# Will this change to a Trainium2 kernel pass its check?

The kernel runs 3 model parts in a row (qformer, siglip, santa) on the 8 cores of one Trainium2 chip. It is written with Tile and Bass and kept as a source tree under src/, which a build step joins into one file. The check builds it, runs it in the instruction-level simulator with the race detector on, and compares the outputs with a reference. The source before the change passes.

## The change

~~~diff
--- a/src/common/order.py
+++ b/src/common/order.py
@@ -53,6 +53,9 @@
         for line, n in marks:
             more = [whole(t) for t in tensors if id(t) not in self.fixed]
             self.done.setdefault((self.lines[line], n), []).extend(more)
+    def tail(self, *engines):
+        for engine in engines:
+            self.mark(engine, self.engines[engine].nop())
     def rest(self, *tensors):
         self.keep([*self.count.items()], *tensors)
     def banks(self, marks, *numbers):
--- a/src/qformer/layer.py
+++ b/src/qformer/layer.py
@@ -30,14 +30,14 @@
         s.keep([marks[2]], plan.q_a, plan.q_b, plan.k_a, plan.k_b)
         s.keep([marks[2]], plan.v, plan.p, plan.pT)
         s.rest(plan.cols_self, *plan.soft.tensors, consts.eye, consts.ones)
+        s.tail("act", "dve")
     wires.push("mix1", lambda rank: [(half_mates(rank), plan.all1[:, rank // 2, :], plan.mix1[:, :])], 4)
 KEYS = range(0, 3), range(3, 11)
 KEYS_BANK = 2
 def source_rows(kit, plan, stream):
     with section(kit, "source_rows") as s:
-        touched = touch(s, 3, plan.w_o[:, 5, 0:384])
         started = close.residual(s, FIRST, plan.b_o, plan.x)
-        pace(s, 4, 5)
+        touch(s, 3, plan.w_o[:, 5, 0:384])
         tiles = (0, 2, "act"), (1, 3, "dve"), (2, 4, "act"), (3, 0, "dve")
         out = [source.turn(s, plan, *tiles[0])]
         gate = s.gate(("pe", s.count["pe"]))
@@ -76,6 +76,7 @@
         s.keep([paired, *projected], plan.all1)
         s.rest(plan.thirds, plan.xn, plan.w_o, plan.w_ck, plan.w_cv, plan.w_2, plan.memT)
         s.rest(plan.cols_a, *plan.stats.tensors, kit.consts.eye, kit.consts.power)
+        s.tail("act", "dve")
     for name in ("keys a", "keys b"):
         wires.swap(name, source.swap(plan, name))
 SCORES = (4, 0, 6)
@@ -123,6 +124,7 @@
         s.banks([mixed[1]], VALUES[1])
         s.keep([marks[2]], plan.cv, *plan.cpT)
         s.rest(plan.cols_a)
+        s.tail("act", "dve")
     wires.push("mix2", lambda rank: [(half_mates(rank), plan.all2[:, rank // 2, :], plan.mix2[:, :])], 4)
 def feed_forward(kit, plan, wires, stream, pack):
     consts, rows, sums, banks, spots = kit.consts, (0, 1), (4, 7), (5, 6), (0, 1)
@@ -163,6 +165,7 @@
         s.rest(pack.cols, plan.cols_c, *plan.stats.tensors, consts.eye, consts.power, consts.eye4, consts.ones, consts.ones4)
         s.keep([summed[1]], plan.hid_rows, plan.b_up)
         s.banks(normed[2:3], 2)
+        s.tail("act", "dve")
     wires.post("parts", [scatter(plan.parts[:, :], plan.part[:, :], "R (S r) n -> S (R r) n")])
 def hand_over(kit, plan, wires, stream, next_plan):
     consts = kit.consts
@@ -193,6 +196,7 @@
         s.banks([done], 0, 5, 6)
         s.rest(plan.rows, plan.wide, plan.y0, plan.g_m, plan.b_m, *plan.stats.tensors[:4])
         s.rest(consts.fold, consts.eye, consts.power)
+        s.tail("dve")
     wires.post("xn0", [gather(plan.all_xn0T[:, :, :], plan.xn0T[:, :], ROWS)])
     with section(kit, "behind_xn0") as s:
         gate = s.gate(delay=LEAVE)
--- a/src/santa/layer.py
+++ b/src/santa/layer.py
@@ -27,6 +27,7 @@
         s.keep([far], plan.own, plan.far)
         s.rest(received, plan.hT, plan.w, plan.b, pack.cols)
         s.rest(kit.consts.ones)
+        s.tail("dve")
     wires.post("qkv", [scatter(plan.received[:, :, :], plan.sent[:, :], "R (S b) n -> S b R n")])
 def attend(kit, plan, wires, stream):
     stream.batch("w_o of santa", kit.lines.opened + 1)
@@ -48,6 +49,7 @@
         s.banks(last[1:], 2)
         s.rest(plan.received, plan.q, plan.k, plan.k_row, plan.kT, plan.v, plan.p, plan.pT)
         s.rest(*plan.soft.tensors, kit.consts.eye)
+        s.tail("dve")
     wires.post("mix", [gather(plan.all_mix[:, :, :], plan.mix[:, :], ROWS)])
 def finish(kit, plan, wires, x):
     with section(kit, "santa_close") as s:
--- a/src/siglip/attention.py
+++ b/src/siglip/attention.py
@@ -65,10 +65,8 @@
     first = chain(s, wide, pairs(1, slice(c.HEAD, c.HEAD + 128)), turned[2:4], start=False)
     mixed = first, chain(s, thin, pairs(1, slice(c.HEAD + 128, 3 * c.HEAD)))
     return turned, exps, mixed
-def send_copies(s, plan, mixed):
-    kit = s.kit
-    copies = lambda tensor: tensor[:, :, :].rearrange("p (c i) n -> p c (i n)", i=2)
-    mix = lambda bank, n: kit.f32(bank)[:n, 0:256].unsqueeze(1).to_broadcast([n, 4, 256])
-    a = add_col(s, "dve", copies(plan.mix_a), mix(2, 128), plan.b_mix[0][:, :], mixed[:1])
-    return a, add_col(s, "act", copies(plan.mix_b), mix(3, c.THIN), plan.b_mix[1][:, :], mixed[1:])
+def finish(s, plan, mixed):
+    flat = lambda tensor: tensor[:, :, :].rearrange("p t n -> p (t n)")
+    a = add_col(s, "dve", flat(plan.mix_a), s.kit.f32(2)[:, 0:256], plan.b_mix[0][:, :], mixed[:1])
+    return a, add_col(s, "act", flat(plan.mix_b), s.kit.f32(3)[: c.THIN, 0:256], plan.b_mix[1][:, :], mixed[1:])
 
--- a/src/siglip/layer.py
+++ b/src/siglip/layer.py
@@ -1,5 +1,6 @@
 from src.common.exchange import gather, scatter
 from src.common.matmul import pace, preload, touch
+from src.common.mesh import half_mates
 from src.common.order import LEAVE, section
 from src.santa import config as after
 from src.santa import project
@@ -15,7 +16,7 @@
         touch(s, 0, plan.w_in[:, 0, 0, :])
         q_out, k_out, v_done, scored, gathered = attention.project(s, plan, received)
         turned, exps, mixed = attention.attend(s, plan, scored, v_done)
-        evacuated = attention.send_copies(s, plan, mixed)
+        evacuated = attention.finish(s, plan, mixed)
         s.keep(evacuated[:1], plan.mix_a)
         s.keep(evacuated[1:], plan.mix_b)
         for n, bank in ((0, 1), (2, 5), (3, 6)):
@@ -28,8 +29,13 @@
         s.rest(plan.xT, plan.w_in, plan.w_qkv, plan.pack.cols, plan.q, plan.k, plan.v, plan.p, plan.pT)
         s.rest(plan.b_heads, *plan.b_mix, *plan.soft.tensors)
         s.rest(kit.consts.eye)
-    thin = scatter(plan.all_b[:, :], plan.mix_b[:, :, :], "R i S n -> S (R i) n")
-    wires.post("mix3", [scatter(plan.all_a[:, :, :], plan.mix_a[:, :, :], "R p S n -> S p R n"), thin])
+        s.tail("act", "dve")
+    def sends(rank):
+        thin = plan.all_b[rank * c.THIN : (rank + 1) * c.THIN, :]
+        for t in range(2):
+            yield half_mates(t), plan.all_a[:, rank, :], plan.mix_a[:, t, :]
+            yield half_mates(t), thin, plan.mix_b[:, t, :]
+    wires.push("mix3", sends, 8)
 def feed_forward(kit, plan, wires, stream, all_y0):
     rows, sums, banks, spots = (5, 6, 7), (3, 4, 2), (0, 6, 1), (7, 5, 0)
     stream.batch("v of santa", kit.lines.opened + 1)
@@ -66,6 +72,7 @@
         s.rest(plan.x1, plan.xn, plan.hmT, plan.hid, plan.hid_rows, plan.b_up, plan.all_a, plan.all_b, plan.w_o, plan.w_thin, plan.w_up)
         s.rest(plan.w_down_a, plan.w_down_b, all_y0, plan.x, plan.b_o, plan.b_down, plan.pack.cols, *plan.stats.tensors)
         s.rest(kit.consts.eye, kit.consts.power, kit.consts.eye4, kit.consts.ones, kit.consts.ones4, kit.consts.zeros)
+        s.tail("act", "dve")
     wires.post("parts3", [scatter(plan.parts[:, :], plan.part[:, :], "R (S r) n -> S (R r) n")])
 def hand_over(kit, plan, wires, stream, next_plan):
     with section(kit, "siglip_fold") as s:
@@ -85,6 +92,7 @@
         s.banks([done], 5)
         s.rest(plan.y1, plan.wide, next_plan.w_kv, *plan.stats.tensors[:4])
         s.rest(kit.consts.fold, kit.consts.eye, kit.consts.power)
+        s.tail("act", "dve")
     wires.post("xn3", [gather(plan.all_xn3T[:, :, :], plan.xn3T[:, :], "R p n -> S p R n")])
     with section(kit, "siglip_widen") as s:
         s.keep([fold.widen(s, plan)], plan.y1_wide, plan.y1)
--- a/src/siglip/plan.py
+++ b/src/siglip/plan.py
@@ -26,7 +26,7 @@
             **lay("act", {"hid_rows": bf(128, c.HIDDEN)}),
             **lay("kv", {"s_xn": bf(128, c.DIM), "hmT": bf(128, c.TILES, c.HALF), "s_hid": bf(128, c.HIDDEN_TILES, c.HALF)}),
             **lay("row", {"x": bf(128, c.ONCE), "x1": bf(128, c.DIM), "wide": bf(16, c.DIM)}),
-            **lay("wire", {"s_mix_a": bf(128, 8, c.HALF), "s_mix_b": bf(c.THIN, 8, c.HALF), "s_all_a": bf(128, 8, c.HALF),
+            **lay("wire", {"s_mix_a": bf(128, 2, c.HALF), "s_mix_b": bf(c.THIN, 2, c.HALF), "s_all_a": bf(128, 8, c.HALF),
                            "s_all_b": bf(128, c.HALF), "s_part": bf(128, c.DIM), "s_parts": bf(128, c.DIM)}, at=22080),
             **lay("wire", {"xn3T": bf(128, 16 * c.TILES), "all_xn3T": bf(128, 8, 16 * c.TILES), "x2_cols": bf(128, 256),
                            "y1_wide": bf(16, 2048), "y1": bf(32, c.DIM)}),
~~~

## Review

The diff adds a method tail to the class in src/common/order.py, which marks a nop on each named engine, and calls it as the last statement of many sections. How do mark, count, keep, rest and the section's end work, and what does a mark after rest change for later waits?

~~~text
$ cat -n src/common/order.py | sed -n '1,80p'
1	from contextlib import contextmanager
2	ENGINES = ("pe", "act", "dve", "pool")
3	RING = 8
4	LEAVE = 2400
5	VECTORS = 3
6	class Lines:
7	    def __init__(self, tc):
8	        names = [*ENGINES, *(f"load{k}" for k in range(RING)), *(f"vec{k}" for k in range(VECTORS))]
9	        self.semaphores = {name: tc.alloc_semaphore(name) for name in names}
10	        self.gate, self.opened = tc.alloc_semaphore("gate"), 0
11	def whole(tensor):
12	    return tensor[tuple(slice(None) for _ in tensor.shape)]
13	class Section:
14	    def __init__(self, kit, lines, done):
15	        self.kit, self.lines, self.done = kit, lines, done
16	        self.count, self.reached, self.first, self.fixed = {}, {}, None, {}
17	        self.engines = {"pe": kit.pe, "act": kit.act, "dve": kit.dve, "pool": kit.pool, "sp": kit.sp}
18	    def mark(self, line, ins, by=1):
19	        ins.then_inc(self.lines[line], by)
20	        self.count[line] = self.count.get(line, 0) + by
21	        self.first = self.first or (line, self.count[line])
22	        return line, self.count[line]
23	    def wait(self, engine, *marks):
24	        for mark in marks:
25	            line, n = mark
26	            if self.reached.get((engine, line), 0) < n:
27	                self.engines[engine].wait_ge(self.lines[line], n)
28	                self.reached[engine, line] = n
29	    def op(self, engine, after, call, *args, **kwargs):
30	        self.wait(engine, *after)
31	        return self.mark(engine, call(*args, **kwargs))
32	    def early(self, engine, *tensors, cols=None):
33	        for tensor in tensors:
34	            spot = tensor[(slice(0, 1),) * len(tensor.shape)]
35	            if engine == "act":
36	                zeros, more = self.kit.consts.zeros, {} if cols is None else {"bias": cols[0:1, :]}
37	                func = self.kit.ACT.Copy if cols is None else self.kit.ACT.Identity
38	                mark = self.op("act", (), self.kit.act.activation, spot, zeros[0:1, 0:1], func, **more)
39	                self.keep([mark], zeros)
40	            else:
41	                mark = self.op(engine, (), self.engines[engine].memset, spot, 0.0)
42	        self.wait(engine, mark)
43	    def gate(self, *marks, delay=0):
44	        self.wait("pool", *marks)
45	        lines = self.kit.lines
46	        self.kit.pool.nop(**({"cycle_cnt": delay} if delay else {})).then_inc(lines.gate, 1)
47	        lines.opened += 1
48	        return lines.opened
49	    def keep(self, marks, *tensors):
50	        for t in tensors:
51	            if id(t) in self.kit.fixed:
52	                self.fixed[id(t)] = t
53	        for line, n in marks:
54	            more = [whole(t) for t in tensors if id(t) not in self.fixed]
55	            self.done.setdefault((self.lines[line], n), []).extend(more)
56	    def rest(self, *tensors):
57	        self.keep([*self.count.items()], *tensors)
58	    def banks(self, marks, *numbers):
59	        self.keep(marks, *(self.kit.arena.banks[k] for k in numbers))
60	@contextmanager
61	def section(kit, name):
62	    done = {}
63	    with kit.tc.tile_critical(name=name, done=done):
64	        s = Section(kit, kit.lines.semaphores, done)
65	        yield s
66	        s.rest()
67	        if s.fixed:
68	            line, n = s.first
69	            done.setdefault((s.lines[line], n), []).extend(whole(t) for t in s.fixed.values())
~~~

Section.mark adds to count and to the semaphore, and rest at lines 56-57 and 66 files every final count in done; line 69 files fixed tensors at the first mark. How does tile_critical in the libraries consume done, and what must its counts be?

~~~text
$ grep -rnE 'tile_critical|done' lib/concourse
(library or docs, not printed)
~~~

The hits in lib/concourse/tile_rust.pyi at lines 849-854 are the signature of tile_critical, whose done maps a semaphore and count to a list of accesses. What does its text say of an access under several counts, of semaphores at the section's end, and of instructions left after the last count?

~~~text
$ cat -n lib/concourse/tile_rust.pyi | sed -n '820,899p'
(library or docs, not printed)
~~~

From the hunk at the attend part of src/siglip/layer.py, whose post becomes a push with 8 as its last argument and targets from half_mates: which waits and tensors do the section, the sends and the readers of all_a and all_b use?

~~~text
$ cat -n src/siglip/layer.py | sed -n '1,80p'
1	from src.common.exchange import gather, scatter
2	from src.common.matmul import pace, preload, touch
3	from src.common.order import LEAVE, section
4	from src.santa import config as after
5	from src.santa import project
6	from src.siglip import attention, close, fold, mlp, weights
7	from src.siglip import config as c
8	def attend(kit, plan, wires, received):
9	    with section(kit, "siglip_attention") as s:
10	        s.early("act", plan.xT[:, 5, :], cols=plan.b_mix[0][:, :])
11	        s.early("dve", plan.xT)
12	        added = weights.add(s, plan)
13	        pace(s, 6, 0)
14	        s.wait("pe", added)
15	        touch(s, 0, plan.w_in[:, 0, 0, :])
16	        q_out, k_out, v_done, scored, gathered = attention.project(s, plan, received)
17	        turned, exps, mixed = attention.attend(s, plan, scored, v_done)
18	        evacuated = attention.send_copies(s, plan, mixed)
19	        s.keep(evacuated[:1], plan.mix_a)
20	        s.keep(evacuated[1:], plan.mix_b)
21	        for n, bank in ((0, 1), (2, 5), (3, 6)):
22	            s.banks([turned[n]], bank)
23	        s.banks(k_out[1:], 4)
24	        s.banks([evacuated[0]], 2)
25	        s.banks([evacuated[1]], 3)
26	        s.banks([exps[3]], 7, 0)
27	        s.keep([*gathered, *k_out], received)
28	        s.rest(plan.xT, plan.w_in, plan.w_qkv, plan.pack.cols, plan.q, plan.k, plan.v, plan.p, plan.pT)
29	        s.rest(plan.b_heads, *plan.b_mix, *plan.soft.tensors)
30	        s.rest(kit.consts.eye)
31	    thin = scatter(plan.all_b[:, :], plan.mix_b[:, :, :], "R i S n -> S (R i) n")
32	    wires.post("mix3", [scatter(plan.all_a[:, :, :], plan.mix_a[:, :, :], "R p S n -> S p R n"), thin])
33	def feed_forward(kit, plan, wires, stream, all_y0):
34	    rows, sums, banks, spots = (5, 6, 7), (3, 4, 2), (0, 6, 1), (7, 5, 0)
35	    stream.batch("v of santa", kit.lines.opened + 1)
36	    with section(kit, "siglip_feed_forward") as s:
37	        s.gate(delay=LEAVE)
38	        preload(s, kit.ACT.Gelu_apprx_tanh)
39	        picked = close.pick(s, plan, all_y0)
40	        close.residual(s, plan, rows, picked, lambda: pace(s, 1, 1))
41	        touch(s, 1, plan.w_thin[:, 0:384])
42	        pace(s, 6, 1)
43	        def fill():
44	            mlp.start(s, plan, sums)
45	            mlp.bias(s, plan, 0, banks[0])
46	            pace(s, 4, 1)
47	        close.first(s, plan, 1)
48	        projected = close.project(s, plan, rows)
49	        kept, normed = close.norm(s, plan, rows, (1, 7, 5), projected, fill)
50	        mlp.bias(s, plan, 1, banks[1])
51	        hid = [mlp.up(s, plan, 0, banks[0], each=normed), mlp.up(s, plan, 1, banks[1])]
52	        mlp.residual(s, plan, sums, kept)
53	        mlp.bias(s, plan, 2, banks[2])
54	        turned = [mlp.turn(s, plan, 0, spots[0], hid[0])]
55	        hid.append(mlp.up(s, plan, 2, banks[2]))
56	        turned.append(mlp.turn(s, plan, 1, spots[1], hid[1]))
57	        for m in range(c.HIDDEN_TILES):
58	            if m == 4:
59	                turned.append(mlp.turn(s, plan, 2, spots[2], hid[2]))
60	            summed = mlp.down(s, plan, m, sums, turned[m // 4])
61	        out = mlp.finish(s, plan, sums, summed)
62	        s.keep(out, plan.part)
63	        for mark, bank in zip(out, sums):
64	            s.banks([mark], bank)
65	        s.banks([*hid, *turned], *banks, *spots)
66	        s.rest(plan.x1, plan.xn, plan.hmT, plan.hid, plan.hid_rows, plan.b_up, plan.all_a, plan.all_b, plan.w_o, plan.w_thin, plan.w_up)
67	        s.rest(plan.w_down_a, plan.w_down_b, all_y0, plan.x, plan.b_o, plan.b_down, plan.pack.cols, *plan.stats.tensors)
68	        s.rest(kit.consts.eye, kit.consts.power, kit.consts.eye4, kit.consts.ones, kit.consts.ones4, kit.consts.zeros)
69	    wires.post("parts3", [scatter(plan.parts[:, :], plan.part[:, :], "R (S r) n -> S (R r) n")])
70	def hand_over(kit, plan, wires, stream, next_plan):
71	    with section(kit, "siglip_fold") as s:
72	        preload(s, kit.ACT.Exp)
73	        s.early("act", plan.y1)
74	        s.early("dve", plan.stats.tensors[0], plan.wide, plan.xn3T)
75	        weights = project.turn_kv(s, next_plan, 0)
76	        pace(s, 2, 1)
77	        summed, seen, rows = fold.rows(s, plan, (3, 4, 2))
78	        s.keep(summed[2:], plan.parts)
79	        pace(s, 5, 1)
80	        done = fold.hand_over(s, plan, 5, after.EPS, seen, rows)
~~~

From the names push, post and half_mates in the diff: where are they defined, and who else uses them?

~~~text
$ grep -rnE 'half_mates|def (push|post|swap|touch|pace|preload|add_col|residual|turn|scatter|gather)|\.push\(|\.tail\(|THIN|fixed|send_copies|mix_cols|remote' src
src/schedule.py:85:    kit.fixed = {id(t) for t in kit.consts.read_only}
src/common/norm.py:39:def turn_once(s, stats, root, normed, part, bank, out, columns=lambda t: slice(t * 128, (t + 1) * 128)):
src/common/kit.py:17:        self.fixed = set()
src/common/mesh.py:4:def half_mates(rank):
src/common/order.py:16:        self.count, self.reached, self.first, self.fixed = {}, {}, None, {}
src/common/order.py:51:            if id(t) in self.kit.fixed:
src/common/order.py:52:                self.fixed[id(t)] = t
src/common/order.py:54:            more = [whole(t) for t in tensors if id(t) not in self.fixed]
src/common/order.py:67:        if s.fixed:
src/common/order.py:69:            done.setdefault((s.lines[line], n), []).extend(whole(t) for t in s.fixed.values())
src/common/vectors.py:35:    def turn(self, s, bank, engine):
src/common/matmul.py:27:def add_col(s, engine, out, in_, col, after=(), scale=None):
src/common/matmul.py:34:def preload(s, func, after=()):
src/common/matmul.py:38:    if s.kit.fixed:
src/common/matmul.py:48:def touch(s, bank, weights):
src/common/matmul.py:52:def pace(s, rounds, bank):
src/common/exchange.py:14:    def post(self, name, sends):
src/common/exchange.py:18:            total += self.cc.remote_dma_broadcast_einops(dst, src, remote_sem=self.slots[name], **form)
src/common/exchange.py:20:    def push(self, name, sends, senders):
src/common/exchange.py:32:            self.cc.remote_dma_fused(transfers)
src/common/exchange.py:34:    def swap(self, name, sends):
src/common/exchange.py:38:                self.cc.remote_dma(dst, src, remote_sem=self.slots[name], **route)
src/common/exchange.py:46:                self.cc.remote_dma(dst, src, remote_sem=slot, **self.route(arm.logical, arm.logical - rank))
src/common/exchange.py:64:def gather(dst, src, pattern, **sizes):
src/common/exchange.py:66:def scatter(dst, src, pattern, **sizes):
src/qformer/selfattn.py:8:def turn(s, plan):
src/qformer/cross.py:32:def turn(s, plan, h, banks, shared):
src/qformer/layer.py:3:from src.common.mesh import half_mates
src/qformer/layer.py:33:    wires.push("mix1", lambda rank: [(half_mates(rank), plan.all1[:, rank // 2, :], plan.mix1[:, :])], 4)
src/qformer/layer.py:126:    wires.push("mix2", lambda rank: [(half_mates(rank), plan.all2[:, rank // 2, :], plan.mix2[:, :])], 4)
src/qformer/source.py:5:def turn(s, plan, m, bank, engine):
src/qformer/source.py:9:def turn_rest(s, plan, m, bank, engine):
src/qformer/source.py:28:def turn_back(s, plan, bank, after):
src/qformer/source.py:38:def swap(plan, name):
src/qformer/mlp.py:7:def residual(s, plan, banks):
src/qformer/mlp.py:18:def turn(s, plan, i, bank, hid):
src/qformer/close.py:7:def residual(s, banks, bias, x):
src/qformer/close.py:10:def residual_turned(s, banks, bias, turned):
src/qformer/close.py:15:def turn_back(s, out, turned, eye, i):
src/qformer/plan.py:84:    def posts(self):
(71 lines in all)
~~~

The stub left open what done promises. src/siglip/layer.py lines 19-32 show mix_a and mix_b kept at evacuated; grep puts push at src/common/exchange.py line 20. Hazards: push arrival counts, wrong half mates, shared wire bytes, a touch bank losing its guard in source_rows, and tail marks. What do post and push send, await and count?

~~~text
$ cat -n src/common/exchange.py | sed -n '1,75p'
1	from concourse import bass, mybir
2	from concourse.libnrt import PhysicalAddress, get_dma_mask_from_physical, logical_to_physical_core_id
3	from src.common.mesh import CORES
4	GROUP = [list(range(CORES))]
5	NODE = 128
6	DIE, ALL_ENGINES = 4, 0xFFFF
7	class Exchange:
8	    def __init__(self, kit, posts):
9	        self.kit, self.posts = kit, posts
10	        shared = [ap for aps in posts.values() for ap in aps]
11	        self.context = kit.tc.collective(replica_groups=GROUP, shared_outs=shared, sems=len(posts))
12	        self.cc = self.context.__enter__()
13	        self.slots = dict(zip(posts, self.cc.sems, strict=True))
14	    def post(self, name, sends):
15	        total = 0
16	        for kind, dst, src, pattern, sizes in sends:
17	            form = {kind: pattern, "sizes": sizes}
18	            total += self.cc.remote_dma_broadcast_einops(dst, src, remote_sem=self.slots[name], **form)
19	        self.cc.wait_inc(self.slots[name], total, acquire=list(self.posts[name]))
20	    def push(self, name, sends, senders):
21	        slot = self.slots[name]
22	        for arm in self.kit.tc.SwitchCoreId([mybir.EngineType.Pool], n=NODE):
23	            rank, transfers = arm.logical % CORES, []
24	            far = self.route(arm.logical, arm.logical ^ DIE)["dma_engine_mask"]
25	            for mask, other in ((ALL_ENGINES & ~far, 0), (far, DIE)):
26	                pieces = []
27	                for ranks, dst, src in sends(rank):
28	                    there = [self.route(arm.logical, arm.logical - rank + r) for r in ranks if (r ^ rank) & DIE == other]
29	                    to = [bass.Dst(dst, rid=way["routing_id"], pnc=way["pid"], write_sem=slot.sem) for way in there]
30	                    pieces += [([src], [one]) for one in to]
31	                transfers.append(bass.RemoteDMATransfer(dma_engine_mask=mask, pieces=pieces))
32	            self.cc.remote_dma_fused(transfers)
33	        self.cc.wait_inc(slot, senders * bin(far).count("1"), acquire=list(self.posts[name]))
34	    def swap(self, name, sends):
35	        for arm in self.kit.tc.SwitchCoreId([mybir.EngineType.Pool], n=NODE):
36	            route = self.route(arm.logical, arm.logical ^ 1)
37	            for dst, src in sends:
38	                self.cc.remote_dma(dst, src, remote_sem=self.slots[name], **route)
39	            total = len(sends) * engines(route)
40	        self.cc.wait_inc(self.slots[name], total, acquire=list(self.posts[name]))
41	    def to_first(self, name, sends):
42	        slot = self.slots[name]
43	        for arm in self.kit.tc.SwitchCoreId([mybir.EngineType.Pool], n=NODE):
44	            rank = arm.logical % CORES
45	            for dst, src in sends(rank):
46	                self.cc.remote_dma(dst, src, remote_sem=slot, **self.route(arm.logical, arm.logical - rank))
47	            if rank == 0:
48	                total = sum(len(sends(r)) * engines(self.route(r, 0)) for r in range(CORES))
49	                self.cc.wait_inc(slot, total, acquire=list(self.posts[name]))
50	    def store_on_first(self, dst, src):
51	        for arm in self.kit.tc.SwitchCoreId([mybir.EngineType.SP], n=NODE):
52	            if arm.logical % CORES == 0:
53	                self.kit.sp.dma_start(dst, src)
54	    @staticmethod
55	    def route(here, there):
56	        source, target = logical_to_physical_core_id(here), logical_to_physical_core_id(there)
57	        address = PhysicalAddress.from_phys(target)
58	        mask = get_dma_mask_from_physical(source, target)
59	        return {"pid": address.pnc, "routing_id": address.rid, "dma_engine_mask": mask}
60	    def close(self):
61	        self.context.__exit__(None, None, None)
62	def engines(route):
63	    return bin(route["dma_engine_mask"]).count("1")
64	def gather(dst, src, pattern, **sizes):
65	    return "repeat", dst, src, pattern, sizes
66	def scatter(dst, src, pattern, **sizes):
67	    return "rearrange", dst, src, pattern, sizes
~~~

Push at src/common/exchange.py lines 27-33 gives every piece the same write_sem and awaits senders times the bits of far. mix3 yields an a and a b piece to each mate. How does remote_dma_fused count write_sem over two pieces to one core?

~~~text
$ grep -rnE 'remote_dma_fused|write_sem|RemoteDMATransfer|pieces' lib/concourse
(library or docs, not printed)
~~~

Those hits gave lib/concourse/kernels/custom_comms/operand.py, which builds a RemoteDMATransfer, but not the count rule. What do the pages in docs say of remote_dma_fused and of write_sem increments by piece or engine?

~~~text
$ grep -rnE 'fused|write_sem|[Pp]ieces|half_mates|done=' docs
(library or docs, not printed)
~~~

The docs grep pointed to docs/trainium-docs/programming-models/02-tile.md lines 118-160; there, a tile listed at more than one key of done= counts as done once each of those keys has been reached, and values count from the section's entry. It gave no push count rule. Which promises must the final count keep, and what order does a marked nop at the end supply?

~~~text
$ cat -n docs/trainium-docs/programming-models/02-tile.md | sed -n '134,176p'
(library or docs, not printed)
~~~

02-tile.md lines 157 and 168 put the previous section's count before later increments (those from other cores aside, line 174), demand exact totals, and make listed values true only if tiles are finished. Tail's nop adds an unlinked increment behind an act or dve operation. Does a nop run on the sequencer or behind the datapath, and where is remote_dma_fused described?

~~~text
$ grep -rnE 'def nop|def remote_dma_fused|class RemoteDMATransfer|class Dst|[Nn][Oo][Pp]s? .*(sequencer|in order|drain|engine|datapath|pipeline|wait)|(sequencer|in order|drain|datapath|pipeline).* [Nn][Oo][Pp]' lib/concourse
(library or docs, not printed)
~~~

The grep left the nop question open: its stub is lib/concourse/bass_primitives_rust.pyi line 174, and remote_dma_fused stands at tile.py line 1141 and bass_core_rust.pyi line 275. On what does a nop execute, and does its increment wait for the work ahead of it?

~~~text
$ cat -n lib/concourse/bass_primitives_rust.pyi | sed -n '160,215p'
(library or docs, not printed)
~~~

The stub at lines 174-191 did not say where a nop executes; it lists a drain-then-increment helper and a nop-then-increment helper apart. The fused count rule also stays unread. Do the pages in docs let a nop's semaphore increment pass an unfinished operation of its engine?

~~~text
$ grep -rnE 'nop\(|\b[Nn]ops?\b|NOP.*semaphore|semaphore.*NOP|increments? .*(overtake|before the earlier|in flight|out of order)|[Ss]emaphore race' docs
(library or docs, not printed)
~~~

The docs answered: docs/trainium-docs/memories/02-psum.md lines 210-214 class nop as a sequencer instruction whose increment waits for dispatch of earlier work, not for its completion, except under forced strict ordering. The rule for write_sem in remote_dma_fused, half_mates, placements at 22080, the moved touch and the readers of all_a and all_b stay unread. Does the check report the semaphore race that tail opens?

## Verdict

1. tail (order.py) marks a nop on act or dve, the same semaphore that the section's operations increment.
2. Before, Section.op attached each such increment to an operation, which adds it at completion (02-psum.md line 214). A nop adds it once earlier work is dispatched, so it can pass the last operation.
3. In siglip_attention the evacuations in finish carry the late dve and act marks. They are kept for mix_a and mix_b (layer.py 19-20), freed banks 2 and 3 (24-25), and rest files the counts at 28-30. Nothing in tail waits for them. The nop can supply the count in place of the evacuation, so a wait for that count can be met by either increment, and the send likely reads unfinished bytes.
4. Section totals stay exact: order.py 66 calls rest after tail, so the nop's count is listed in done. This closes the total count, not step 3.
5. mix3 now pushes an a and a b piece to each mate, and exchange.py 33 awaits 8 times the far engines. Whether write_sem rises per piece is open.
6. Also open: half_mates, the smaller mix_a and mix_b at 22080, who reads all_a and all_b, and, in source_rows, the touch moved behind residual and the dropped pace(s, 4, 5).
7. The nop weighs most: nothing in tail orders its increment behind that of the engine's last operation. Semaphore race.

Forecast: semaphore race.

## The check

~~~text
tile_stack_qformer_siglip_santa.py: 41 modules, 2021 lines
E   concourse.bass_interp.WorkerRaceCondition: Worker process crashed during simulation: 1 (exit code 1), 2 (exit code 1), 3 (exit code 1), 4 (exit code 1), 5 (exit code 1), 6 (exit code 1), 7 (exit code 1), 8 (exit code 1)
E   Worker 1 raised bass_rust.SemaphoreRace: Pool (I-6285) waits for semaphore $102 act >= 10, which can be met by Activation (I-296) (incremented it to 1), Activation (I-415) (incremented it to 2), Activation (I-417) (incremented it to 3), Activation (I-469) (incremented it to 4), Activation (I-471) (incremented it to 5), Activation (I-473) (incremented it to 6), Activation (I-475) (incremented it to 7), Activation (I-477) (incremented it to 8), Activation (I-504) (incremented it to 9), Activation (I-519) (incremented it to 10) and also by Activation (I-296) (incremented it to 1), Activation (I-415) (incremented it to 2), Activation (I-417) (incremented it to 3), Activation (I-469) (incremented it to 4), Activation (I-471) (incremented it to 5), Activation (I-473) (incremented it to 6), Activation (I-475) (incremented it to 7), Activation (I-477) (incremented it to 8), Activation (I-504) (incremented it to 9), Activation (I-520) (incremented it to 11): on hardware the wait may pass after either.
E   (The other workers' errors are in this exception's `raised`, and on stderr.)
1 failed
~~~

## Finding the cause

The check confirms the race: Pool's wait for act at 10 can be met by I-519 or by I-520. Where in check.log do I-519, I-520 or I-6285 get a line of src/ or an instruction kind?

~~~text
$ grep -rnE 'I-(519|520|6285)\b.{0,200}|src/[a-z/]+\.py:[0-9]+|order.py' check.log
29:bass_rust.SemaphoreRace: Pool (I-6279) waits for semaphore $102 act >= 10, which can be met by Activation (I-296) (incremented it to 1), Activation (I-415) (incremented it to 2), Activation (I-417) (incremented it to 3), Activation (I-469) (incremented it to 4), Activation (I-471) (incremented it to 5), Activation (
43:bass_rust.SemaphoreRace: Pool (I-6276) waits for semaphore $102 act >= 10, which can be met by Activation (I-296) (incremented it to 1), Activation (I-415) (incremented it to 2), Activation (I-417) (incremented it to 3), Activation (I-469) (incremented it to 4), Activation (I-471) (incremented it to 5), Activation (
57:bass_rust.SemaphoreRace: Pool (I-6273) waits for semaphore $102 act >= 10, which can be met by Activation (I-296) (incremented it to 1), Activation (I-415) (incremented it to 2), Activation (I-417) (incremented it to 3), Activation (I-469) (incremented it to 4), Activation (I-471) (incremented it to 5), Activation (
71:bass_rust.SemaphoreRace: Pool (I-6288) waits for semaphore $102 act >= 10, which can be met by Activation (I-296) (incremented it to 1), Activation (I-415) (incremented it to 2), Activation (I-417) (incremented it to 3), Activation (I-469) (incremented it to 4), Activation (I-471) (incremented it to 5), Activation (
85:bass_rust.SemaphoreRace: Pool (I-6285) waits for semaphore $102 act >= 10, which can be met by Activation (I-296) (incremented it to 1), Activation (I-415) (incremented it to 2), Activation (I-417) (incremented it to 3), Activation (I-469) (incremented it to 4), Activation (I-471) (incremented it to 5), Activation (
99:bass_rust.SemaphoreRace: Pool (I-6282) waits for semaphore $102 act >= 10, which can be met by Activation (I-296) (incremented it to 1), Activation (I-415) (incremented it to 2), Activation (I-417) (incremented it to 3), Activation (I-469) (incremented it to 4), Activation (I-471) (incremented it to 5), Activation (
113:bass_rust.SemaphoreRace: Pool (I-6291) waits for semaphore $102 act >= 10, which can be met by Activation (I-296) (incremented it to 1), Activation (I-415) (incremented it to 2), Activation (I-417) (incremented it to 3), Activation (I-469) (incremented it to 4), Activation (I-471) (incremented it to 5), Activation 
127:bass_rust.SemaphoreRace: Pool (I-6294) waits for semaphore $102 act >= 10, which can be met by Activation (I-296) (incremented it to 1), Activation (I-415) (incremented it to 2), Activation (I-417) (incremented it to 3), Activation (I-469) (incremented it to 4), Activation (I-471) (incremented it to 5), Activation 
142:E   Worker 1 raised bass_rust.SemaphoreRace: Pool (I-6285) waits for semaphore $102 act >= 10, which can be met by Activation (I-296) (incremented it to 1), Activation (I-415) (incremented it to 2), Activation (I-417) (incremented it to 3), Activation (I-469) (incremented it to 4), Activation (I-471) (incremented i
~~~

That output lacks such a line; the first tail call is in src/qformer/layer.py. Separately, the touch that moved behind residual in source_rows is open: where are tail's names and the pieces of source_rows used in src/qformer?

~~~text
$ grep -rnE 'tail|touch\(|residual\(|pace\(|source_rows|\.first' src
src/schedule.py:40:        qformer.source_rows(kit, one, stream)
src/schedule.py:41:        qformer.first_close(kit, one, wires, stream)
src/common/order.py:16:        self.count, self.reached, self.first, self.fixed = {}, {}, None, {}
src/common/order.py:21:        self.first = self.first or (line, self.count[line])
src/common/order.py:56:    def tail(self, *engines):
src/common/order.py:71:            line, n = s.first
src/common/matmul.py:48:def touch(s, bank, weights):
src/common/matmul.py:52:def pace(s, rounds, bank):
src/qformer/layer.py:20:        columns = scalars.first_close(s, plan, 2)
src/qformer/layer.py:33:        s.tail("act", "dve")
src/qformer/layer.py:37:def source_rows(kit, plan, stream):
src/qformer/layer.py:38:    with section(kit, "source_rows") as s:
src/qformer/layer.py:39:        started = close.residual(s, FIRST, plan.b_o, plan.x)
src/qformer/layer.py:40:        touch(s, 3, plan.w_o[:, 5, 0:384])
src/qformer/layer.py:79:        s.tail("act", "dve")
src/qformer/layer.py:127:        s.tail("act", "dve")
src/qformer/layer.py:138:            touch(s, 3, weights[:, 5, 0:384])
src/qformer/layer.py:139:        pace(s, 4, 3)
src/qformer/layer.py:144:            pace(s, 4, 3)
src/qformer/layer.py:153:        mlp.residual(s, plan, sums)
src/qformer/layer.py:168:        s.tail("act", "dve")
src/qformer/layer.py:183:        pace(s, 3, 1)
src/qformer/layer.py:185:        pace(s, 4, 1)
src/qformer/layer.py:199:        s.tail("dve")
src/qformer/mlp.py:7:def residual(s, plan, banks):
src/qformer/close.py:7:def residual(s, banks, bias, x):
src/santa/layer.py:19:        pace(s, 1, 3)
src/santa/layer.py:30:        s.tail("dve")
src/santa/layer.py:52:        s.tail("dve")
src/santa/layer.py:57:        close.residual(s, plan, x)
src/santa/layer.py:58:        touch(s, 2, plan.w_o[:, 15, :])
src/santa/layer.py:59:        pace(s, 5, 2)
src/santa/close.py:3:def residual(s, plan, x):
src/siglip/layer.py:14:        pace(s, 6, 0)
src/siglip/layer.py:16:        touch(s, 0, plan.w_in[:, 0, 0, :])
src/siglip/layer.py:32:        s.tail("act", "dve")
src/siglip/layer.py:46:        close.residual(s, plan, rows, picked, lambda: pace(s, 1, 1))
src/siglip/layer.py:47:        touch(s, 1, plan.w_thin[:, 0:384])
src/siglip/layer.py:48:        pace(s, 6, 1)
src/siglip/layer.py:52:            pace(s, 4, 1)
(48 lines in all)
~~~

The count rule of remote_dma_fused is still open; the earlier grep pointed to lib/concourse/tile.py line 1141. How often does a piece raise write_sem at its destination?

~~~text
$ cat -n lib/concourse/tile.py | sed -n '1138,1200p'
(library or docs, not printed)
~~~

lib/concourse/tile.py lines 1155-1157 tie an increment to a transfer and engine, so two pieces to one core likely count once. check.log gave no source line for I-519 or I-520; the grep printed the tails up to src/siglip/layer.py:32. Does a wait for the engine's own last count before the nop remove the race?

The message names a Pool wait for act >= 10 that I-519, or I-520 ahead of it, can meet. I-519 is likely the last activation before a tail and I-520 the nop of tail in src/common/order.py, which raises the same act line to 11. Section.mark counts it like an operation, but the page 02-psum.md says that a nop executes on the sequencer and, forced strict ordering aside, waits for dispatch of earlier instructions, not for their completion. The nop's increment can thus be the tenth while the activation still executes, and Pool, which likely waits there ahead of a send, can start it before its source is written. The change's new method tail set this off; dve tails have the same form. A wait for the engine's own last count ahead of the nop orders both increments and keeps the tail.

~~~diff
--- a/src/common/order.py
+++ b/src/common/order.py
@@ -55,6 +55,7 @@
             self.done.setdefault((self.lines[line], n), []).extend(more)
     def tail(self, *engines):
         for engine in engines:
+            self.wait(engine, (engine, self.count.get(engine, 0)))
             self.mark(engine, self.engines[engine].nop())
     def rest(self, *tensors):
         self.keep([*self.count.items()], *tensors)
~~~

The nop can no longer add its increment before the engine's last operation completes, so the race on act at 10 should go away, and likely its dve counterparts too. The check likely passes; the parts of mix3 left open, its counts and half mates, are the main remaining risk.

~~~text
tile_stack_qformer_siglip_santa.py: 41 modules, 2022 lines
Relative error of output 0 in the simulator: 4.840e-03
Relative error of output 1 in the simulator: 6.041e-03
Relative error of output 2 in the simulator: 6.837e-03
1 passed
~~~

## Why

In src/common/order.py the new method tail let a nop raise the same act or dve semaphore that the engine's operations raise, with no wait in between. By 02-psum.md, a nop's increment waits until earlier instructions are dispatched, not complete, except under forced strict ordering. The first run raised SemaphoreRace on worker 1: Pool's wait for act >= 10 could be met by I-519 or by I-520. No printed line ties I-520 to src/, but one added line, tail's wait for the engine's own last count, made the check pass with the rest of the change in place. In these runs, the version whose sections ended in marked nops failed without a wait for the engine's last count and passed with it, while the source before the change passed without such nops.

Read before the verdict: src/common/order.py:1-80, lib/concourse/tile_rust.pyi:820-899, src/siglip/layer.py:1-80, src/common/exchange.py:1-75, docs/trainium-docs/programming-models/02-tile.md:134-176, lib/concourse/bass_primitives_rust.pyi:160-215.
